# Will this change to a Trainium2 kernel pass its check?

The kernel runs 3 model parts in a row (internlm, longf, tinymoe) on the 8 cores of one Trainium2 chip. It is written with Tile and Bass and kept as a source tree under src/, which a build step joins into one file. The check builds it, runs it in the instruction-level simulator with the race detector on, and compares the outputs with a reference. The source before the change passes.

## The change

~~~diff
--- a/src/common/arena.py
+++ b/src/common/arena.py
@@ -9,16 +9,16 @@
 C = B + 38912
 LAST = C + 3 * PIECE
 assert LAST + 1152 <= 229344
-SLOTS = [A, B, A + PIECE, A + 2 * PIECE, R1 + 1664, R1 + 13952, C, B + PIECE, B + 2 * PIECE, R1 + 26240, C + PIECE, C + 2 * PIECE]
+SLOTS = [A, B, A + PIECE, A + 2 * PIECE, R1 + 1664, R1 + 13952, C, B + PIECE, B + 2 * PIECE, C + PIECE, C + 2 * PIECE, R1 + 26240]
 BANKS = {
     0: "x transposed (chunks 0..7); scores of units 6, 7 and 8; scores of longf units 12, 15; longf output, down and the sum of its parts; expert sum",
-    1: "x transposed (chunks 8..15); q/k transposed of tiles 3, 4; scores of unit 8; weights of unit 9; internlm output, the rest and tile 0; longf down; expert sum",
-    2: "q/k/v, even tiles; scores of unit 9; longf k of tile 0; weights of odd longf units; longf up; expert sum",
-    3: "q/k/v, odd tiles; scores of unit 9; longf q/v of tile 0; mix of odd longf units; longf up; gate, even",
-    4: "q/k transposed of tiles 0..2, weights of a unit transposed; x1 transposed; norms; up, even",
-    5: "scores, even units; internlm output for longf; longf k of tile 1; longf up; gate, odd; added slices",
-    6: "scores, odd units; internlm output for longf; longf q/v of tile 1; y0 turned back; longf down; up, odd",
-    7: "gates of the expert layer; mix of a unit; y0 of tile 0 turned back; longf down; rows of the expert layer (5 and 6 too); expert sum",
+    1: "x transposed (chunks 8..15); q/k transposed of tile 4; scores of unit 8; weights of unit 9; internlm output, the last tile for longf, tile 0 and the rest; longf down; expert sum",
+    2: "q/k/v, even tiles; scores of unit 9; longf k of the second tile; weights of odd longf units; longf up; y0 turned back; expert sum",
+    3: "q/k/v, odd tiles; internlm output for longf; scores of unit 9; longf q/v of the second tile; mix of odd longf units; longf up; y0 of tile 0 turned back; gate, even",
+    4: "q/k transposed of tiles 0..3, weights of a unit transposed; x1 transposed; norms; up, even",
+    5: "scores, even units; internlm output for longf; longf k of the first tile; longf up; gate, odd; added slices",
+    6: "scores, odd units; internlm output for longf; longf q/v of the first tile; longf down; up, odd",
+    7: "mix of a unit; gates of the expert layer; longf down; rows of the expert layer (5 and 6 too); expert sum",
 }
 class Places:
     def __init__(self, tensors):
--- a/src/internlm/deliver.py
+++ b/src/internlm/deliver.py
@@ -6,17 +6,18 @@
 def pe(k):
     pe, t, s = k.nc.tensor, k.t, k.s
     pe.wait_ge(s.yp, 2)
-    for n, (bank, rows, parts) in enumerate(((6, 128, [t.yT[:, j, b] for j in range(OWN) for b in range(BLOCKS)]), (7, FIRST, [t.yT0[:, b] for b in range(BLOCKS)]))):
+    pe.wait_ge(s.ge, 3)
+    for n, (bank, rows, parts) in enumerate(((2, 128, [t.yT[:, j, b] for j in range(OWN) for b in range(BLOCKS)]), (3, FIRST, [t.yT0[:, b] for b in range(BLOCKS)]))):
         for m, part in enumerate(parts):
             last = pe.transpose(k.bank16[bank][0:rows, 128 * m : 128 * m + 128], part, t.ident)
         last.then_inc(s.nt, 1)
 def act(k):
     a, t, s = k.nc.scalar, k.t, k.s
     a.wait_ge(s.nt, 1)
-    a.copy(t.yn.rearrange("t j n -> t (j n)"), k.bank16[6]).then_inc(s.nv, 1)
+    a.copy(t.yn.rearrange("t j n -> t (j n)"), k.bank16[2]).then_inc(s.nv, 1)
     a.wait_ge(s.x2s, X_OUT)
     a.wait_ge(s.nt, 2)
-    a.copy(t.yn0, k.bank16[7][0:FIRST, 0 : 128 * BLOCKS]).then_inc(s.nv, 1)
+    a.copy(t.yn0, k.bank16[3][0:FIRST, 0 : 128 * BLOCKS]).then_inc(s.nv, 1)
 def pool(k, ranks):
     g, t, s = k.nc.gpsimd, k.t, k.s
     for arm in g.switch_core_id(n=IDS):
--- a/src/longf/mlp.py
+++ b/src/longf/mlp.py
@@ -50,10 +50,11 @@
     if q == 0:
         if tile == 0:
             pe.wait_ge(s.xf, 1)
-            pe.wait_ge(s.ys, 2)
+            pe.wait_ge(s.ys, 3)
             k.stream.wait(pe, "bdown", "wd")
         else:
-            pe.wait_ge(s.nv, 2)
+            pe.wait_ge(s.me, FIRST_UNIT + UNITS)
+            pe.wait_ge(s.ex, FIRST_UNIT + UNITS)
         for lo, hi in parts:
             pe.matmul(y[:, lo:hi], t.quarter[32:33, :], t.rows[32:33, lo:hi], start=True, stop=False, skip_group_check=True)
     pe.wait_ge(s.ge, q + 1)
--- a/src/order/longf.py
+++ b/src/order/longf.py
@@ -25,44 +25,38 @@
 def pe(k):
     for u in (10, 11, 12):
         attend.scores_pe(k, u)
+    first.first_pe(k, 0, 1)
     attend.turn_pe(k, 10)
-    first.first_pe(k, 0, 1)
+    attend.scores_pe(k, 13)
     attend.turn_pe(k, 11)
     attend.mix_pe(k, 10)
+    attend.scores_pe(k, 14)
     first.first_pe(k, 1, 2)
     attend.turn_pe(k, 12)
     attend.mix_pe(k, 11)
-    first.first_pe(k, 2, 4)
+    attend.scores_pe(k, 15)
+    first.first_pe(k, 2, 3)
+    attend.turn_pe(k, 13)
     attend.mix_pe(k, 12)
-    for u in (13, 14, 15):
-        attend.scores_pe(k, u)
-    first.rest_begin_pe(k, False)
-    first.rest_pe(k, False, 2, 0, 4)
-    attend.turn_pe(k, 13)
-    first.rest_pe(k, False, 2, 4, 8)
+    first.first_pe(k, 3, 4)
     attend.turn_pe(k, 14)
     attend.mix_pe(k, 13)
-    first.rest_pe(k, False, 3, 0, 4)
     attend.turn_pe(k, 15)
     attend.mix_pe(k, 14)
-    first.rest_pe(k, False, 3, 4, 8)
     attend.mix_pe(k, 15)
 def act(k):
-    for step, u in zip("xxtxttxxtxtt", (10, 11, 10, 12, 11, 12, 13, 14, 13, 15, 14, 15)):
+    for step, u in zip("xxtxtxtxtxtt", (10, 11, 10, 12, 11, 13, 12, 14, 13, 15, 14, 15)):
         (attend.exp_act if step == "x" else attend.turned_act)(k, u)
 def dve(k):
     steps = {"m": attend.max_dve, "w": attend.weigh, "o": attend.mixed_dve}
-    for step, u in zip("mmwmwowoo", (10, 11, 10, 12, 11, 10, 12, 11, 12)):
+    for step, u in zip("mmwmwomwomwomwowoo", (10, 11, 10, 12, 11, 10, 13, 12, 11, 14, 13, 12, 15, 14, 13, 15, 14, 15)):
         steps[step](k, u)
     first.first_dve(k)
-    for step, u in zip("mmwmwowoo", (13, 14, 13, 15, 14, 13, 15, 14, 15)):
-        steps[step](k, u)
-    first.rest_dve(k, False)
     gates.diagonal_dve(k)
 def pool(k):
     for arm in k.nc.gpsimd.switch_core_id(n=IDS):
+        scatter.send(k, arm)
         gather.first_part(k, arm)
-        scatter.send(k, arm)
         gather.rest_part(k, arm)
 PROGRAMS = (sp, pool, pe, act, dve)
 
--- a/src/order/mlp.py
+++ b/src/order/mlp.py
@@ -14,18 +14,18 @@
     mplan.load_pieces(k, 6, 7)
     enter.sent_sp(k, (0, 1, 2))
 def pe(k):
+    output.begin_pe(k)
+    first.rest_begin_pe(k, False)
+    for b in (2, 3):
+        first.rest_pe(k, False, b, 0, 8)
+    gates.pe(k)
+    output.pe(k)
     first.rest_begin_pe(k, True)
-    first.rest_pe(k, True, 2, 0, 8)
-    gates.pe(k)
-    output.begin_pe(k)
-    first.rest_pe(k, True, 3, 0, 4)
-    output.pe(k)
-    first.rest_pe(k, True, 3, 4, 8)
     output.pair_pe(k)
-    warm.pe(k, 2, 5)
+    first.rest_pe(k, True, 2, 0, 4)
     mlp.turn_pe(k)
-    warm.pe(k, 4, 5)
-    deliver.pe(k)
+    first.rest_pe(k, True, 2, 4, 8)
+    first.rest_pe(k, True, 3, 0, 8)
     for q in range(3):
         mlp.up_pe(k, q)
     for tile in range(2):
@@ -40,12 +40,11 @@
         enter.pick_pe(k)
         enter.pair_pe(k)
         enter.spread_scale_pe(k)
-        warm.pe(k, 15, 5)
-    enter.idle_pe(k, 16, 5)
+    deliver.pe(k)
+    warm.pe(k, 8, 5)
 def act(k):
     output.act(k)
     k.nc.scalar.preload_act_table_set("gelu_apprx_tanh_and_others")
-    deliver.act(k)
     for q in range(3):
         mlp.gelu_act(k, q)
     k.nc.scalar.preload_act_table_set("natural_log_exp_and_others")
@@ -55,11 +54,13 @@
     for _ in enter.owners(k.nc.scalar):
         enter.squares_act(k)
         enter.rms_act(k)
+    deliver.act(k)
 def dve(k):
+    first.rest_dve(k, False)
     gates.dve(k)
     output.dve(k)
+    mlp.turned_dve(k)
     first.rest_dve(k, True)
-    mlp.turned_dve(k)
     output.rest_dve(k)
     for tile in range(2):
         parts.copy(k, tile, k.nc.vector)
@@ -70,11 +71,10 @@
         enter.scaled_dve(k)
 def pool(k):
     mlp.share_pool(k)
-    first.add_pool(k)
-    deliver.pool(k, range(4, 8))
     parts.pool(k, 0)
     parts.pool(k, 1)
+    first.add_pool(k)
     enter.pool(k)
-    deliver.pool(k, range(4))
+    deliver.pool(k, range(8))
 PROGRAMS = (sp, pool, pe, act, dve)
 
--- a/src/tinymoe/experts.py
+++ b/src/tinymoe/experts.py
@@ -7,7 +7,7 @@
     pe, t, s, j = k.nc.tensor, k.t, k.s, PIECES.index((kind, e))
     if j == 0:
         pe.wait_ge(s.hs, SOURCES)
-        pe.wait_ge(s.ge, 3)
+        pe.wait_ge(s.nv, 2)
     if e >= 2:
         pe.wait_ge(s.sl if kind == "gate" else s.hd, e - 1)
     w, acc = getattr(t, f"piece{j}"), rows(k, kind, e)
--- a/src/tinymoe/plan.py
+++ b/src/tinymoe/plan.py
@@ -24,7 +24,7 @@
     zone_a = [(s.tx, 2 * TILES), (s.sq, there(TILES - 1)), (s.acc, TILES)]
     units = [(s.pv, UNITS)]
     sends = [(s.nt, 2), (s.x1s, MIX_OUT), (s.x1ps, PART_OUT), (s.x2s, X_OUT)]
-    return [[(s.tx, 6), (s.sq, 9)], [], zone_a, zone_a, units, units, [(s.lo, 1)], [(s.oo, 3)], [(s.oo, 3)], sends, [(s.up, 3)], [(s.dn, 2), (s.yp, 2)]][j]
+    return [[(s.tx, 6), (s.sq, 9)], [], zone_a, zone_a, units, units, [(s.lo, 1)], [(s.oo, 3)], [(s.oo, 3)], [(s.up, 3)], [(s.dn, 2), (s.yp, 2)], sends][j]
 def small(k):
     parts = [(k.t.gt, k.ins["tinymoe_gates"][:]), (k.t.gm, k.ins["tinymoe_g_m"].rearrange("(p c) -> p c", c=CHUNKS))]
     return [(*k.stream.book(name, 1), *part) for name, part in zip(("gates", "gm"), parts)]
~~~

## Review

The diff moves deliver.pe and deliver.act behind the owners loops and changes waits on s.nv, s.ys, s.me, s.ex, s.ge and s.nt. Which lines of src increment or wait on these semaphores?

~~~text
$ grep -rnE 's\.(nv|ys|yp|nt|ge|me|ex|xf)\b' src
src/tinymoe/gates.py:16:    pe.wait_ge(s.me, FIRST_UNIT + UNITS)
src/tinymoe/experts.py:10:        pe.wait_ge(s.ge, 3)
src/tinymoe/plan.py:26:    sends = [(s.nt, 2), (s.x1s, MIX_OUT), (s.x1ps, PART_OUT), (s.x2s, X_OUT)]
src/tinymoe/plan.py:27:    return [[(s.tx, 6), (s.sq, 9)], [], zone_a, zone_a, units, units, [(s.lo, 1)], [(s.oo, 3)], [(s.oo, 3)], sends, [(s.up, 3)], [(s.dn, 2), (s.yp, 2)]][j]
src/tinymoe/enter.py:64:    pe.wait_ge(s.ge, 3)
src/internlm/output.py:44:    pe.wait_ge(s.ys, 2 if own else 1)
src/internlm/output.py:60:    dve.tensor_copy(t.own0, y[:, :, 0:FIRST]).then_inc(k.s.ys, 1)
src/internlm/output.py:64:    dve.tensor_copy(t.own if own else t.pf[:, :, 2:4], rest).then_inc(k.s.ys, 1)
src/internlm/output.py:68:    g.wait_ge(s.ys, 1)
src/internlm/output.py:69:    g.tensor_tensor(t.yT0, t.own0, t.pr0, ALU.add).then_inc(s.yp, 1)
src/internlm/output.py:71:    g.wait_ge(s.ys, 3)
src/internlm/output.py:72:    g.tensor_tensor(t.yT[:, :, 2:4], t.own, t.pr[:, :, 2:4], ALU.add).then_inc(s.yp, 1)
src/internlm/attend.py:20:        free += [(k.s.ex, u - 1)] if u >= GROUP else []
src/internlm/attend.py:22:        free += [(k.s.ve, TILES)] if g else [(k.s.ex, u)]
src/internlm/attend.py:34:    free = [(k.s.ex, 9)] if u == 9 else [(k.s.te, u), (k.s.ke, min(u // GROUP + 2, 4))]
src/internlm/attend.py:40:    free = [(k.s.ve, i + 1), *([(k.s.me, u)] if u else [])]
src/internlm/deliver.py:8:    pe.wait_ge(s.yp, 2)
src/internlm/deliver.py:12:        last.then_inc(s.nt, 1)
src/internlm/deliver.py:15:    a.wait_ge(s.nt, 1)
src/internlm/deliver.py:16:    a.copy(t.yn.rearrange("t j n -> t (j n)"), k.bank16[6]).then_inc(s.nv, 1)
src/internlm/deliver.py:18:    a.wait_ge(s.nt, 2)
src/internlm/deliver.py:19:    a.copy(t.yn0, k.bank16[7][0:FIRST, 0 : 128 * BLOCKS]).then_inc(s.nv, 1)
src/internlm/deliver.py:30:                g.wait_ge(s.nv, 1)
src/internlm/deliver.py:32:            g.wait_ge(s.nv, 2)
src/internlm/gather.py:6:    g.wait_ge(s.me, GROUP * (ORDER.index(i) + 1))
src/internlm/gather.py:21:    k.nc.gpsimd.wait_ge(k.s.ys, 1)
src/internlm/gather.py:25:    k.nc.gpsimd.wait_ge(k.s.ys, 2)
src/common/softmax.py:27:    act.activation(ring(k, "p", u, n), s[:, 0:n], ACT.Exp, bias=k.t.stat[:, u, 0:1], accum_out=k.t.stat[:, u, 1:2]).then_inc(k.s.ex, 1)
src/common/softmax.py:29:    k.nc.vector.wait_ge(k.s.ex, u + 1)
src/common/softmax.py:63:    copy(dst, mix).then_inc(k.s.me, 1)
src/order/attention.py:80:    output.next_pe(k, 0, 5, [(s.ex, 5)])
src/order/attention.py:82:    output.next_pe(k, 1, 6, [(s.ex, 6)])
src/order/attention.py:97:    lproject.pe(k, 1, 1, (s.ex, 10))
src/order/attention.py:102:    output.next_pe(k, 2, 5, [(s.ex, 5)])
src/order/attention.py:104:    output.next_pe(k, 3, 6, [(s.ex, 6)])
src/order/attention.py:120:    lproject.pe(k, 1, 0, (s.ex, 10))
src/longf/parts.py:27:    k.nc.tensor.wait_ge(k.s.xf, 2)
src/longf/output.py:10:    pe.wait_ge(s.ex, FIRST_UNIT + UNITS)
src/longf/output.py:38:    layernorm.scale_dve(k, 0, 1, k.t.x1, k.t.vec[:, 1]).then_inc(k.s.xf, 1)
src/longf/output.py:39:    k.nc.vector.wait_ge(k.s.xf, 1)
(51 lines in all)
~~~

The listing (40 of 51 lines) shows internlm/output.py lines 44 to 72 raising s.ys and s.yp and waiting on s.ys. From the hunk of src/order/mlp.py that reorders first.rest_pe: which banks do these parts use, and what does each wait on?

~~~text
$ cat -n src/internlm/output.py | sed -n '1,76p'
1	from src.common.matmul import accumulate
2	from src.common.types import ALU
3	from src.internlm.config import BLOCKS, FIRST, HEAD_CHUNKS, MIX_IN, OWN, PART_IN, TILE0, UNITS, block
4	def chunks(k, slot, b, tokens=slice(0, 128)):
5	    t = k.t
6	    return [(block(t.wo[:, c], b), t.mixT[:, slot, c // 2, c % 2, tokens]) for c in range(HEAD_CHUNKS)]
7	def next_pe(k, slot, bank, free):
8	    pe, t, s, own = k.nc.tensor, k.t, k.s, slot < OWN
9	    for sem, value in free:
10	        pe.wait_ge(sem, value)
11	    pe.wait_ge(getattr(s, f"x1t{slot}"), MIX_IN)
12	    for b in range(2):
13	        out = k.bank[bank][:, 128 * b : 128 * b + 128]
14	        if own:
15	            pe.matmul(out, block(t.xo[:, slot], b), t.ident, start=b == 0, stop=False, skip_group_check=True)
16	        last = accumulate(pe, out, chunks(k, slot, b), new=b == 0 and not own, done=not own)
17	    if not own:
18	        last.then_inc(s.pp, 1)
19	def add_pe(k, j, bank):
20	    k.nc.tensor.wait_ge(getattr(k.s, f"x1p{j}"), PART_IN)
21	    part = k.t.pr[:, j, 0:2].rearrange("p b t -> p (b t)")
22	    k.nc.tensor.matmul(k.bank[bank][:, 0:256], k.t.ident, part, start=False, stop=True, skip_group_check=True).then_inc(k.s.ob, 1)
23	def part_dve(k, j, bank):
24	    k.nc.vector.wait_ge(k.s.pp, j + 1)
25	    k.nc.vector.tensor_copy(k.t.pf[:, j, 0:2].rearrange("p b t -> p (b t)"), k.bank[bank][:, 0:256]).then_inc(k.s.pc, 1)
26	def next_dve(k, j, bank):
27	    k.nc.vector.wait_ge(k.s.ob, j + 1)
28	    k.nc.vector.tensor_copy(k.t.yT[:, j, 0:2].rearrange("p b t -> p (b t)"), k.bank[bank][:, 0:256]).then_inc(k.s.yb0, 1)
29	def first_pe(k, lo, hi):
30	    pe, t, s, y = k.nc.tensor, k.t, k.s, k.bank[1].rearrange("p (b t) -> p b t", b=BLOCKS)
31	    if lo == 0:
32	        pe.wait_ge(getattr(s, f"x1t{TILE0}"), MIX_IN)
33	        for sem, value in ((s.te, UNITS), (s.pc, 2), (s.yb0, 2)):
34	            pe.wait_ge(sem, value)
35	    for b in range(lo, hi):
36	        last = accumulate(pe, y[:, b], chunks(k, TILE0, b), new=b == 0, done=False)
37	        last = pe.matmul(y[:, b, 0:FIRST], block(t.xo0, b), t.ident[0:FIRST, 0:FIRST], start=False, stop=b == BLOCKS - 1, skip_group_check=True)
38	    if hi == BLOCKS:
39	        last.then_inc(s.oo, 1)
40	def rest_block(k, b):
41	    return k.bank[1][:, 256 * (b - 2) : 256 * (b - 1)]
42	def rest_begin_pe(k, own):
43	    pe, t, s = k.nc.tensor, k.t, k.s
44	    pe.wait_ge(s.ys, 2 if own else 1)
45	    for b in (2, 3) if own else ():
46	        for j in range(OWN):
47	            out = rest_block(k, b)[:, 128 * j : 128 * j + 128]
48	            pe.matmul(out, block(t.xo[:, j], b), t.ident, start=b == 2 and j == 0, stop=False, skip_group_check=True)
49	def rest_pe(k, own, b, first, end):
50	    t, tiles = k.t, slice(0, OWN) if own else slice(OWN, 2 * OWN)
51	    pairs = ((block(t.wo[:, c], b), t.mixT[:, tiles, c // 2, c % 2]) for c in range(first, end))
52	    new = not own and b == 2 and first == 0
53	    last = accumulate(k.nc.tensor, rest_block(k, b), pairs, new=new, done=end == HEAD_CHUNKS)
54	    if b == BLOCKS - 1 and end == HEAD_CHUNKS:
55	        last.then_inc(k.s.oo, 1)
56	def first_dve(k):
57	    dve, t, y = k.nc.vector, k.t, k.bank[1].rearrange("p (b t) -> p b t", b=BLOCKS)
58	    dve.wait_ge(k.s.oo, 1)
59	    dve.tensor_copy(t.pf0, y[:, :, FIRST:128])
60	    dve.tensor_copy(t.own0, y[:, :, 0:FIRST]).then_inc(k.s.ys, 1)
61	def rest_dve(k, own):
62	    dve, t, rest = k.nc.vector, k.t, k.bank[1].rearrange("p (b j t) -> p j b t", b=2, j=OWN)
63	    dve.wait_ge(k.s.oo, 3 if own else 2)
64	    dve.tensor_copy(t.own if own else t.pf[:, :, 2:4], rest).then_inc(k.s.ys, 1)
65	def add_pool(k):
66	    g, t, s = k.nc.gpsimd, k.t, k.s
67	    g.wait_ge(s.x1p2, PART_IN)
68	    g.wait_ge(s.ys, 1)
69	    g.tensor_tensor(t.yT0, t.own0, t.pr0, ALU.add).then_inc(s.yp, 1)
70	    g.wait_ge(s.x1p3, PART_IN)
71	    g.wait_ge(s.ys, 3)
72	    g.tensor_tensor(t.yT[:, :, 2:4], t.own, t.pr[:, :, 2:4], ALU.add).then_inc(s.yp, 1)
~~~

Lines 42 to 55 show rest_begin_pe for own waiting on s.ys 2; in lines 65 to 72 add_pool raises s.yp after s.ys 1 and again after s.ys 3. The diff regroups the pe, act, dve and pool programs around these calls. What is the full present order of each engine program in src/order/mlp.py?

~~~text
$ cat -n src/order/mlp.py | sed -n '1,80p'
1	from src.common import warm
2	from src.internlm import deliver
3	from src.internlm import output as first
4	from src.longf import finish, mlp, output, parts, plan, scatter
5	from src.tinymoe import enter, gates
6	from src.tinymoe import plan as mplan
7	def sp(k):
8	    scatter.out_sp(k)
9	    plan.load_rows(k, "wd", 4, 6)
10	    mplan.load_pieces(k, 2, 3)
11	    mlp.out_sp(k)
12	    mplan.load_pieces(k, 3, 6)
13	    parts.out_sp(k)
14	    mplan.load_pieces(k, 6, 7)
15	    enter.sent_sp(k, (0, 1, 2))
16	def pe(k):
17	    first.rest_begin_pe(k, True)
18	    first.rest_pe(k, True, 2, 0, 8)
19	    gates.pe(k)
20	    output.begin_pe(k)
21	    first.rest_pe(k, True, 3, 0, 4)
22	    output.pe(k)
23	    first.rest_pe(k, True, 3, 4, 8)
24	    output.pair_pe(k)
25	    warm.pe(k, 2, 5)
26	    mlp.turn_pe(k)
27	    warm.pe(k, 4, 5)
28	    deliver.pe(k)
29	    for q in range(3):
30	        mlp.up_pe(k, q)
31	    for tile in range(2):
32	        for q in range(3):
33	            mlp.down_pe(k, tile, q)
34	    parts.begin_pe(k)
35	    warm.pe(k, 3, 5)
36	    parts.add_pe(k)
37	    finish.pe(k)
38	    for _ in enter.owners(k.nc.tensor):
39	        warm.pe(k, 4, 5)
40	        enter.pick_pe(k)
41	        enter.pair_pe(k)
42	        enter.spread_scale_pe(k)
43	        warm.pe(k, 15, 5)
44	    enter.idle_pe(k, 16, 5)
45	def act(k):
46	    output.act(k)
47	    k.nc.scalar.preload_act_table_set("gelu_apprx_tanh_and_others")
48	    deliver.act(k)
49	    for q in range(3):
50	        mlp.gelu_act(k, q)
51	    k.nc.scalar.preload_act_table_set("natural_log_exp_and_others")
52	    for tile in range(2):
53	        parts.copy(k, tile, k.nc.scalar)
54	    finish.act(k)
55	    for _ in enter.owners(k.nc.scalar):
56	        enter.squares_act(k)
57	        enter.rms_act(k)
58	def dve(k):
59	    gates.dve(k)
60	    output.dve(k)
61	    first.rest_dve(k, True)
62	    mlp.turned_dve(k)
63	    output.rest_dve(k)
64	    for tile in range(2):
65	        parts.copy(k, tile, k.nc.vector)
66	    finish.dve(k)
67	    for _ in enter.owners(k.nc.vector):
68	        enter.picked_dve(k)
69	        enter.scale_dve(k)
70	        enter.scaled_dve(k)
71	def pool(k):
72	    mlp.share_pool(k)
73	    first.add_pool(k)
74	    deliver.pool(k, range(4, 8))
75	    parts.pool(k, 0)
76	    parts.pool(k, 1)
77	    enter.pool(k)
78	    deliver.pool(k, range(4))
79	PROGRAMS = (sp, pool, pe, act, dve)
~~~

Lines 38 to 44 show the owners loop, with warm.pe(k, 15, 5) in it and enter.idle_pe(k, 16, 5) behind it; the diff drops both and moves deliver.pe from line 28 to behind the loop. enter.py line 64 waits on s.ge. Which banks do pick_pe, pair_pe, spread_scale_pe and idle_pe write, which waits do they hold, and who reads those banks?

~~~text
$ cat -n src/tinymoe/enter.py | sed -n '1,80p'
1	from src.common import root, warm
2	from src.common.consts import REP
3	from src.common.exchange import send_all
4	from src.common.routes import IDS, NEAR, order, rank
5	from src.common.types import ACT, ALU
6	from src.tinymoe.config import CHUNKS, HALF, ROWS, ROWS_IN, SOURCES
7	def owners(engine):
8	    for arm in engine.switch_core_id(n=IDS):
9	        if rank(arm) < SOURCES:
10	            yield arm
11	def idle_pe(k, count, bank):
12	    for arm in k.nc.tensor.switch_core_id(n=IDS):
13	        warm.pe(k, 0 if rank(arm) < SOURCES else count, bank)
14	def squares_act(k):
15	    k.nc.scalar.wait_ge(k.s.yb, 1)
16	    k.nc.scalar.activation(k.t.xn, k.t.y1b, ACT.Square, accum_out=k.t.ln[:, 4:5]).then_inc(k.s.rq, 1)
17	def pair_pe(k):
18	    k.nc.tensor.wait_ge(k.s.rq, 1)
19	    k.nc.tensor.wait_ge(k.s.yb, 1)
20	    k.nc.tensor.matmul(k.bank[4][:, 388:389], k.t.pair, k.t.ln[:, 4:5], start=True, stop=True).then_inc(k.s.rq, 1)
21	def rms_act(k):
22	    t, rq = k.t, k.s.rq
23	    k.nc.scalar.wait_ge(rq, 2)
24	    root.act(k, rq, 2, k.bank[4][:, 388:389], t.ln[:, 5:6], t.ln[:, 6:7], 1.0 / HALF, t.eps6)
25	def pick_pe(k):
26	    pe, t = k.nc.tensor, k.t
27	    pe.wait_ge(k.s.dd, 2)
28	    pe.wait_ge(k.s.yb, 1)
29	    columns = t.y1b.rearrange("r (q c) -> r c q", c=CHUNKS)
30	    for c in range(CHUNKS):
31	        for h in range(2):
32	            out = k.bank[7][32 * h : 32 * h + 32, ROWS * c : ROWS * c + ROWS]
33	            last = pe.matmul(out, columns[:, c], t.pick[:, ROWS * h : ROWS * h + ROWS], start=True, stop=True, skip_group_check=True)
34	    last.then_inc(k.s.hp, 1)
35	def scale_dve(k):
36	    k.nc.vector.wait_ge(k.s.rq, 4)
37	    k.nc.vector.tensor_scalar(k.t.pickr, k.t.pick[0:64, 0:ROWS], k.t.ln[0:64, 6:7], None, ALU.mult).then_inc(k.s.xs, 1)
38	def scales(k):
39	    return k.bank[4][0:64, 392 : 392 + ROWS]
40	def spread_scale_pe(k):
41	    k.nc.tensor.wait_ge(k.s.xs, 1)
42	    k.nc.tensor.matmul(scales(k), k.t.onesf, k.t.pickr, start=True, stop=True).then_inc(k.s.hp, 1)
43	    k.nc.tensor.wait_ge(k.s.hw, 2)
44	def picked_dve(k):
45	    k.nc.vector.wait_ge(k.s.hp, 1)
46	    k.nc.vector.tensor_copy(k.t.picked.rearrange("p c t -> p (c t)"), k.bank[7][0:64, 0 : ROWS * CHUNKS]).then_inc(k.s.hw, 1)
47	def scaled_dve(k):
48	    k.nc.vector.wait_ge(k.s.hw, 1)
49	    k.nc.vector.wait_ge(k.s.hp, 2)
50	    k.nc.vector.tensor_tensor(k.t.hown, k.t.picked, scales(k).unsqueeze(1).to_broadcast([64, CHUNKS, ROWS]), ALU.mult).then_inc(k.s.hw, 1)
51	def sent_sp(k, cores):
52	    for arm in k.nc.sync.switch_core_id(n=IDS):
53	        if rank(arm) in cores:
54	            k.nc.sync.wait_ge(k.s.hw, 2)
55	def pool(k):
56	    g, t, s = k.nc.gpsimd, k.t, k.s
57	    for arm in g.switch_core_id(n=IDS):
58	        if rank(arm) < SOURCES:
59	            g.wait_ge(s.hw, 2)
60	            send_all(g, arm, {peer: [(t.hx[:, rank(arm)], t.hown, 0)] for peer in order(rank(arm))}, getattr(s, f"x5r{rank(arm)}"), s.x5s, NEAR)
61	def spread_pe(k):
62	    pe, t, s = k.nc.tensor, k.t, k.s
63	    pe.wait_ge(s.con, REP)
64	    pe.wait_ge(s.ge, 3)
65	    pe.wait_ge(s.dc, 2)
66	    pe.wait_ge(s.dd, 2)
67	    for r in range(SOURCES):
68	        pe.wait_ge(getattr(s, f"x5r{r}"), ROWS_IN)
69	        pe.matmul(k.bank[5 + r][:, 0 : ROWS * CHUNKS], t.rep[0:64, :], t.hx[:, r], start=True, stop=True).then_inc(s.hr, 1)
70	def gain_dve(k):
71	    dve, t = k.nc.vector, k.t
72	    k.stream.wait(dve, "gm")
73	    for r in range(SOURCES):
74	        dve.wait_ge(k.s.hr, r + 1)
75	        rows = k.bank[5 + r][:, 0 : ROWS * CHUNKS].rearrange("p (c t) -> p c t", c=CHUNKS)
76	        dve.tensor_tensor(t.h[:, r], rows, t.gm.unsqueeze(2).to_broadcast([128, CHUNKS, ROWS]), ALU.mult).then_inc(k.s.hs, 1)
~~~

spread_pe (lines 61 to 69) writes bank 5 onward and waits on s.ge, s.dc and s.dd; idle_pe only repeats warm.pe, and picks in bank 7 end under s.hw. In deliver.act a wait on s.x2s stands between the two copies. Does deliver.pool, now for range(8), reach X_OUT before it needs s.nv 2?

~~~text
$ cat -n src/internlm/deliver.py | sed -n '1,50p'
1	from src.common.exchange import send
2	from src.common.routes import CORES, EIGHT, IDS, rank, to_any
3	from src.internlm.config import BLOCKS, FIRST, MATES, MIX_OUT, OWN, PART_OUT, columns_of, tile_of
4	from src.longf.config import X_OUT
5	SENDS = 2 * (OWN + 1)
6	def pe(k):
7	    pe, t, s = k.nc.tensor, k.t, k.s
8	    pe.wait_ge(s.yp, 2)
9	    for n, (bank, rows, parts) in enumerate(((6, 128, [t.yT[:, j, b] for j in range(OWN) for b in range(BLOCKS)]), (7, FIRST, [t.yT0[:, b] for b in range(BLOCKS)]))):
10	        for m, part in enumerate(parts):
11	            last = pe.transpose(k.bank16[bank][0:rows, 128 * m : 128 * m + 128], part, t.ident)
12	        last.then_inc(s.nt, 1)
13	def act(k):
14	    a, t, s = k.nc.scalar, k.t, k.s
15	    a.wait_ge(s.nt, 1)
16	    a.copy(t.yn.rearrange("t j n -> t (j n)"), k.bank16[6]).then_inc(s.nv, 1)
17	    a.wait_ge(s.x2s, X_OUT)
18	    a.wait_ge(s.nt, 2)
19	    a.copy(t.yn0, k.bank16[7][0:FIRST, 0 : 128 * BLOCKS]).then_inc(s.nv, 1)
20	def pool(k, ranks):
21	    g, t, s = k.nc.gpsimd, k.t, k.s
22	    for arm in g.switch_core_id(n=IDS):
23	        me = rank(arm)
24	        if me not in ranks:
25	            continue
26	        die = me // MATES
27	        for lo, at, n in columns_of(me):
28	            for j in range(OWN):
29	                row = 128 * tile_of(die, j)
30	                g.wait_ge(s.nv, 1)
31	                send(g, to_any(arm, 0), t.y0[row : row + 128, lo : lo + n], t.yn[:, j, at : at + n], s.y0r, s.y0s)
32	            g.wait_ge(s.nv, 2)
33	            send(g, to_any(arm, 0), t.y0[FIRST * die : FIRST * die + FIRST, lo : lo + n], t.yn0[:, at : at + n], s.y0r, s.y0s)
34	def arrived_sp(k):
35	    sp, s = k.nc.sync, k.s
36	    sp.wait_ge(s.x1s, MIX_OUT)
37	    sp.wait_ge(s.x1ps, PART_OUT)
38	    sp.wait_ge(s.y0s, EIGHT * SENDS)
39	    for arm in sp.switch_core_id(n=IDS):
40	        if rank(arm) == 0:
41	            sp.wait_ge(s.y0r, EIGHT * CORES * SENDS)
42	    sp.clobber_nop([sp.lower_ap(k.t.y0)])
43	    sp.nop().then_inc(s.y0d, 1)
44	def rest_sp(k):
45	    for arm in k.nc.sync.switch_core_id(n=IDS):
46	        if rank(arm) == 0:
47	            k.nc.sync.wait_ge(k.s.pa, 2)
~~~

deliver.pool waits on s.nv and no send on s.x2s stands there, so the X_OUT that deliver.act awaits must come from elsewhere (open). Moved hazards: t.yT and t.own live longer in SBUF, t.yn is written later; slots of pieces 9, 10, 11 permuted; banks 2 and 3 reused. Which bases and SLOTS does src/common/arena.py give?

~~~text
$ cat -n src/common/arena.py | sed -n '1,80p'
1	from src.common.types import BF, F32
2	CONST = 16512
3	R1 = CONST + 3136
4	R2 = R1 + 43904
5	R4 = R2 + 41504
6	A = R4 + 10336
7	PIECE = 12288
8	B = A + 3 * PIECE
9	C = B + 38912
10	LAST = C + 3 * PIECE
11	assert LAST + 1152 <= 229344
12	SLOTS = [A, B, A + PIECE, A + 2 * PIECE, R1 + 1664, R1 + 13952, C, B + PIECE, B + 2 * PIECE, R1 + 26240, C + PIECE, C + 2 * PIECE]
13	BANKS = {
14	    0: "x transposed (chunks 0..7); scores of units 6, 7 and 8; scores of longf units 12, 15; longf output, down and the sum of its parts; expert sum",
15	    1: "x transposed (chunks 8..15); q/k transposed of tiles 3, 4; scores of unit 8; weights of unit 9; internlm output, the rest and tile 0; longf down; expert sum",
16	    2: "q/k/v, even tiles; scores of unit 9; longf k of tile 0; weights of odd longf units; longf up; expert sum",
17	    3: "q/k/v, odd tiles; scores of unit 9; longf q/v of tile 0; mix of odd longf units; longf up; gate, even",
18	    4: "q/k transposed of tiles 0..2, weights of a unit transposed; x1 transposed; norms; up, even",
19	    5: "scores, even units; internlm output for longf; longf k of tile 1; longf up; gate, odd; added slices",
20	    6: "scores, odd units; internlm output for longf; longf q/v of tile 1; y0 turned back; longf down; up, odd",
21	    7: "gates of the expert layer; mix of a unit; y0 of tile 0 turned back; longf down; rows of the expert layer (5 and 6 too); expert sum",
22	}
23	class Places:
24	    def __init__(self, tensors):
25	        self.tensors, self.used = tensors, set()
26	    def __getattr__(self, name):
27	        self.used.add(name)
28	        return self.tensors[name]
29	def place(nc, places):
30	    return Places({n: nc.alloc_sbuf_tensor_at(n, list(shape), dtype, offset=at)[:] for n, (at, shape, dtype) in places.items()})
31	def banks(nc):
32	    every = nc.alloc_psum_tensor("banks", [128, 8, 512], F32)
33	    return [every[:, b] for b in range(8)], [every[:, b].bitcast(BF) for b in range(8)], every[:]
~~~

arena.py lines 2 to 12 gave the bases and SLOTS, not the tiles: piece 9 moves to C + PIECE, piece 10 to C + 2 * PIECE, piece 11 to R1 + 26240. Where do entries relative to R1, C or LAST and the tiles yT, yn, own, pr, pf lie?

~~~text
$ grep -rnE '\((R1|C|LAST|B|R2|R4)( \+ [^,]*)?, \(|"(yn|yn0|yT|yT0|own|own0|pr|pr0|pf|pf0|wo|mixT|xo|xo0)":' src
src/tinymoe/plan.py:9:    "h": (R1 + 41600, (128, 3, 12, 32), BF), "y2": (R2 + 28288, (96, 1536), BF), "part": (R2 + 3712, (128, 12, 96), BF),
src/tinymoe/plan.py:10:    "sg": (R2 + 19072, (128, 2, 4, 96), F32), "hid3": (R2 + 12928, (128, 2, 4, 96), BF),
src/tinymoe/plan.py:11:    "got": (R4, (128, 8, 96), BF), "goth": (R4 + 1536, (64, 8, 96), BF), "gm": (R4 + 6400, (128, 12), BF), "gt": (R4 + 6432, (96, 5), BF),
src/tinymoe/plan.py:12:    "gtf": (R4 + 6464, (96, 5), F32), "gb": (R4 + 6496, (128, 5, 96), F32), "xn": (R4 + 8416, (128, 384), BF), "hown": (R4 + 9184, (64, 12, 32), BF), "hx": (R2 + 32128, (64, 3, 12, 32), BF),
src/tinymoe/plan.py:13:    "tb": (R4 + 9952, (96, 192), BF), "onesf": (LAST, (64, 64), F32), "pickr": (LAST + 256, (64, 32), F32), "picked": (LAST + 384, (64, 12, 32), BF), "diag": (R2 + 19072, (96, 5, 96), BF),
src/internlm/plan.py:7:    "gain": (R1, (128, 16), BF), "cs": (R1 + 32, (128, 2, 5, 64), BF), "ssq": (R1 + 1312, (128, 8), F32), "rms": (R1 + 1344, (128, 8), F32),
src/internlm/plan.py:8:    "lnv": (R1 + 1376, (128, 8), F32), "stat": (R1 + 1408, (128, 16, 4), F32), "rot": (R1 + 1664, (128, 2, 4, 3, 64), F32),
src/internlm/plan.py:9:    "qk": (R1 + 7808, (128, 2, 3, 128), BF), "qkT": (R1 + 9344, (128, 3, 640), BF), "v": (R1 + 13184, (128, 5, 128), BF), "hT": (R1 + 14464, (128, 2, 16, 128), BF),
src/internlm/plan.py:10:    "p": (R1 + 22656, (128, 2, 640), BF), "pn": (R1 + 25216, (128, 2, 640), BF), "pT": (R1 + 27776, (128, 2, 640), BF),
src/internlm/plan.py:11:    "mine": (R1 + 30336, (128, 5, 256), BF), "xo": (R1 + 32896, (128, 2, 512), BF), "xo0": (R1 + 34944, (64, 512), BF),
src/internlm/plan.py:12:    "yT": (R1 + 36992, (128, 2, 4, 128), BF), "yT0": (R1 + 39040, (128, 4, 64), BF), "yn": (R1 + 39552, (128, 2, 512), BF), "yn0": (R1 + 38528, (64, 512), BF),
src/internlm/plan.py:13:    "junk": (R4, (128, 2048), BF),
src/internlm/plan.py:15:    "wo": (W, (128, 8, 512), BF), "mixT": (W + 8192, (128, 5, 4, 2, 128), BF),
src/internlm/plan.py:16:    "pf": (B + 3 * PIECE, (128, 2, 4, 128), BF), "pr": (R4 + 4096, (128, 2, 4, 128), BF), "pf0": (R1 + 35968, (128, 4, 64), BF), "pr0": (R1 + 36480, (128, 4, 64), BF),
src/internlm/plan.py:17:    "own": (C + 34560, (128, 2, 2, 128), F32), "own0": (R1 + 26240, (128, 4, 64), F32),
src/longf/plan.py:6:    "q": (R2, (128, 2, 256), BF), "kk": (R2 + 1024, (128, 2, 384), BF), "vv": (R2 + 2560, (128, 3, 192), BF),
src/longf/plan.py:7:    "lx": (R2 + 3712, (128, 2, 6, 128), BF), "p2": (R2 + 6784, (128, 2, 384), BF), "lown": (R2 + 8320, (128, 6, 64), BF), "lmix": (R2 + 9088, (64, 3, 256), BF),
src/longf/plan.py:8:    "mixo": (R2 + 10624, (128, 6, 64), BF), "tmp": (R2 + 11392, (128, 384), F32), "x1": (R2 + 12928, (128, 384), F32),
src/longf/plan.py:9:    "x1b": (R2 + 14464, (128, 384), BF), "x1T": (R2 + 15232, (128, 3, 2, 64), BF), "xg": (R2 + 16000, (128, 4, 3, 2, 64), BF), "hid": (R2 + 19072, (128, 6, 256), BF),
src/longf/plan.py:10:    "part2": (R2 + 22144, (128, 2, 768), BF), "w3": (R2 + 22144, (128, 6, 128), BF), "pn2": (R2 + 25216, (128, 2, 384), BF), "pT2": (R2 + 26752, (128, 2, 384), BF), "got2": (R2 + 28288, (128, 4, 384), BF), "x1l": (R2 + 31360, (128, 384), BF),
src/longf/plan.py:11:    "y1b": (R2 + 34432, (128, 384), BF), "rows": (R2 + 35200, (128, 1536), BF), "vec": (R2 + 38272, (128, 4, 384), BF),
src/longf/plan.py:12:    "bn": (R2 + 41408, (128, 6), F32), "mv": (R2 + 41440, (128, 2), F32),
src/longf/plan.py:13:    "ln": (R2 + 41472, (128, 8), F32),
src/longf/plan.py:14:    "wq2": (C, (128, 6, 192), BF), "wk2": (C + 2304, (128, 6, 192), BF), "wv2": (C + 4608, (128, 6, 192), BF), "wo2": (C + 6912, (128, 6, 768), BF),
src/longf/plan.py:15:    "wu": (C + 16128, (128, 6, 768), BF), "wd": (C + 25344, (128, 6, 768), BF),
~~~

src/longf/plan.py and src/internlm/plan.py place wu at C + 16128, wd at C + 25344 and own at C + 34560; yn, yn0 lie from R1 + 38528 on, where slot R1 + 26240 ends. The order/longf.py hunk interleaves scores 13 to 15 with turns and mixes: which banks and waits do they take in src/longf/attend.py?

~~~text
$ cat -n src/longf/attend.py | sed -n '1,70p'
1	from src.common import softmax
2	from src.common.consts import RANKED
3	from src.longf.config import FIRST_UNIT, HALO, HEADS
4	def where(u):
5	    t, h = divmod(u - FIRST_UNIT, HEADS)
6	    return t, h, 256 + 128 * t
7	def scores_bank(k, u):
8	    return k.bank[(5, 6, 0)[(u - FIRST_UNIT) % 3]]
9	def scores_pe(k, u):
10	    t, h, n = where(u)
11	    if u == FIRST_UNIT:
12	        free = [(k.s.ld, 2), (k.s.la, 2), (k.s.con, RANKED)]
13	    else:
14	        free = {1: [], 2: [(k.s.ex, FIRST_UNIT)]}.get(u - FIRST_UNIT, [(k.s.ex, u - 2)])
15	    if u == FIRST_UNIT + HEADS:
16	        free = [*free, (k.s.x2h, HALO)]
17	    rows, b = slice(64 * (h % 2), 64 * (h % 2) + 64), h // 2
18	    masks = [(k.t.near, 128)] if t == 0 else [(k.t.far, 0), (k.t.near, 256)]
19	    softmax.scores_pe(k, u, scores_bank(k, u), [(k.t.q[rows, b, 128 * t : 128 * t + 128], k.t.kk[rows, b, 0:n], 0)], masks, free)
20	def max_dve(k, u):
21	    softmax.max_dve(k, u, scores_bank(k, u), where(u)[2])
22	def exp_act(k, u):
23	    softmax.exp_act(k, u, scores_bank(k, u), where(u)[2])
24	def weigh(k, u):
25	    softmax.weigh(k, u, where(u)[2])
26	def turn_pe(k, u):
27	    softmax.turn_pe(k, u, where(u)[2], k.bank16[4 - 2 * (u % 2)], [(k.s.te, u - 1)])
28	def turned_act(k, u):
29	    softmax.turned(k, u, where(u)[2], k.bank16[4 - 2 * (u % 2)], k.nc.scalar)
30	def mix_bank(k, u):
31	    return k.bank[7 - 4 * (u % 2)][0:64, 0:128]
32	def mix_pe(k, u):
33	    t, h, n = where(u)
34	    free = [(k.s.me, max(u - 1, FIRST_UNIT))]
35	    softmax.mix_pe(k, u, mix_bank(k, u), [k.t.vv[:, j, 64 * h : 64 * h + 64] for j in range(n // 128)], free)
36	def mixed_dve(k, u):
37	    t, h, n = where(u)
38	    softmax.mixed(k, u, mix_bank(k, u), k.t.lmix[:, h, 128 * t : 128 * t + 128], k.nc.vector)
~~~

Lines 14 and 27 to 34 close the unit order: scores 13, 14, 15 reuse banks 5, 6, 0 after s.ex 11, 12, 13, turns wait on s.te u-1 and mixes on s.me max(u-1, FIRST_UNIT). The src/order/mlp.py hunk puts output.begin_pe before rest_begin_pe: which banks, waits and readers does src/longf/output.py hold?

~~~text
$ cat -n src/longf/output.py | sed -n '1,60p'
1	from src.common import layernorm
2	from src.common.consts import PAIR
3	from src.common.types import ALU
4	from src.longf.config import CHUNKS, FIRST_UNIT, HALF, HEADS, MIX_IN, QUARTER, UNITS
5	def rows(k):
6	    return [k.bank[0][64 * h : 64 * h + 64, 0:HALF] for h in range(2)]
7	def begin_pe(k):
8	    pe, t, s, y = k.nc.tensor, k.t, k.s, rows(k)
9	    k.stream.wait(pe, "bo", "wo2")
10	    pe.wait_ge(s.ex, FIRST_UNIT + UNITS)
11	    pe.wait_ge(s.con, PAIR)
12	    pe.wait_ge(s.xl, 1)
13	    for h in range(2):
14	        pe.matmul(y[h], t.ones[0:1, 0:64], t.rows[0:1, 768 + HALF * h : 768 + HALF * h + HALF], start=True, stop=False, skip_group_check=True)
15	    for h in range(2):
16	        columns = y[h].rearrange("t (a n) -> t a n", n=QUARTER)
17	        for out, c in ((columns[:, 0, 0:128], 2 * h), (columns[:, 1, 0:128], 2 * h + 1), (columns[:, :, 128:QUARTER], 4 + h)):
18	            pe.matmul(out, t.lown[:, c], t.ident, start=False, stop=False, skip_group_check=True)
19	def pe(k):
20	    pe, t, s, y = k.nc.tensor, k.t, k.s, rows(k)
21	    for c in range(CHUNKS):
22	        for core in {2 * c // HEADS, (2 * c + 1) // HEADS}:
23	            pe.wait_ge(getattr(s, f"x3r{core}"), MIX_IN)
24	        for h in range(2):
25	            last = pe.matmul(y[h], t.mixo[:, c], t.wo2[:, c, HALF * h : HALF * h + HALF], start=False, stop=c == CHUNKS - 1, skip_group_check=True)
26	    last.then_inc(s.lo, 1)
27	def pair_pe(k):
28	    layernorm.pair_pe(k, 0)
29	def dve(k):
30	    dve, t, s, y = k.nc.vector, k.t, k.s, k.bank[0][:, 0:HALF]
31	    k.stream.wait(dve, "vec")
32	    dve.wait_ge(s.lo, 1)
33	    layernorm.stats_dve(k, 0, y)
34	    layernorm.spread_dve(k, 0)
35	    layernorm.centre_dve(k, y, t.vec[:, 0])
36	    layernorm.scale_dve(k, 0, 1, t.x1b, t.vec[:, 1]).then_inc(s.xb, 1)
37	def rest_dve(k):
38	    layernorm.scale_dve(k, 0, 1, k.t.x1, k.t.vec[:, 1]).then_inc(k.s.xf, 1)
39	    k.nc.vector.wait_ge(k.s.xf, 1)
40	    k.nc.vector.tensor_tensor(k.t.x1l, k.t.x1, k.t.x1b, ALU.subtract).then_inc(k.s.xf, 1)
41	def act(k):
42	    layernorm.deviation_act(k, 0)
~~~

Longf output takes bank 0 and waits on s.ex for all units, and output.rest_dve raises s.xf behind gates.dve on the vector engine. From the experts.py hunk, where the PE wait becomes s.nv 2, and from piece 11 waiting on sends: what stands first on each engine in src/order/experts.py?

~~~text
$ cat -n src/order/experts.py | sed -n '1,75p'
1	from src.common import warm
2	from src.internlm import deliver
3	from src.longf import finish
4	from src.tinymoe import down, enter, experts, plan, reduce
5	def sp(k):
6	    plan.load_pieces(k, 7, 15)
7	def pe(k):
8	    enter.spread_pe(k)
9	    warm.pe(k, 2, 2)
10	    for e in range(5):
11	        experts.pe(k, "gate", e)
12	        experts.pe(k, "up", e)
13	        if e:
14	            down.pe(k, e - 1)
15	    down.pe(k, 4)
16	    warm.pe(k, 7, 3)
17	    reduce.sum_pe(k)
18	def act(k):
19	    k.nc.scalar.preload_act_table_set("silu_and_others")
20	    for e in range(5):
21	        experts.silu_act(k, e)
22	    for n in (1, 3):
23	        reduce.copy(k, n, k.nc.scalar)
24	def dve(k):
25	    enter.gain_dve(k)
26	    for e in range(5):
27	        experts.hidden_dve(k, e)
28	    for n in (0, 2):
29	        reduce.copy(k, n, k.nc.vector)
30	    reduce.sum_dve(k)
31	def pool(k):
32	    finish.pool(k)
33	    reduce.scatter_pool(k)
34	    reduce.finish_pool(k)
35	PROGRAMS = (sp, pool, pe, act, dve)
36	ARRIVAL, LAST = (deliver.arrived_sp,), (deliver.rest_sp, finish.arrived_sp)
~~~

The wait on s.nv 2 stands in experts.pe, yet line 9 runs warm.pe(k, 2, 2) before it, right behind spread_pe, whose waits do not name s.nv. deliver.act copies t.yn from bank 2 as moved. From that call: does src/common/warm.py write the bank, which columns, and with any wait?

~~~text
$ cat -n src/common/warm.py | sed -n '1,30p'
1	def ones_pe(k, count, bank):
2	    k.nc.tensor.wait_ge(k.s.con, 1)
3	    rows = k.t.ones.unsqueeze(1).to_broadcast([128, 4, 128])
4	    for _ in range(count):
5	        k.nc.tensor.matmul(k.bank[bank], k.t.ones, rows, start=True, stop=True)
6	def pe(k, count, bank):
7	    rows = k.t.ident.unsqueeze(1).to_broadcast([128, 4, 128])
8	    for _ in range(count):
9	        k.nc.tensor.matmul(k.bank[bank], k.t.ident, rows, start=True, stop=True)
~~~

warm.py lines 6 to 9 write the whole bank with no wait, so warm.pe(k, 2, 2) may overwrite bank 2 before the copy unless a wait of spread_pe covers s.nv. From lines 65 and 66 of enter.py: who raises s.dc and s.dd in src/longf, and which banks do the longf files name?

~~~text
$ grep -rnE '\b(dc|dd)\b|bank(16)?\[|every|wait_ge\(s\.(ys|nv|xf|xb|me|ge)' src/longf
src/longf/parts.py:10:    (engine.tensor_copy if dve else engine.copy)(k.t.part2[:, tile, lo:hi], output_of(k, tile)[:, lo:hi]).then_inc(k.s.dc if dve else k.s.dd, 1)
src/longf/parts.py:14:        g.wait_ge(s.dc, tile + 1)
src/longf/parts.py:15:        g.wait_ge(s.dd, tile + 1)
src/longf/parts.py:22:    k.nc.sync.wait_ge(k.s.dc, 2)
src/longf/parts.py:24:    return k.bank[0][:, 0:HALF]
src/longf/parts.py:26:    k.nc.tensor.wait_ge(k.s.dc, 1)
src/longf/output.py:6:    return [k.bank[0][64 * h : 64 * h + 64, 0:HALF] for h in range(2)]
src/longf/output.py:30:    dve, t, s, y = k.nc.vector, k.t, k.s, k.bank[0][:, 0:HALF]
src/longf/mlp.py:10:    pe.wait_ge(s.xb, 1)
src/longf/mlp.py:12:        last = pe.transpose(k.bank16[4][:, 128 * c : 128 * c + 128], k.t.x1b[:, 128 * c : 128 * c + 128], k.t.ident)
src/longf/mlp.py:16:    k.nc.vector.tensor_copy(k.t.x1T.rearrange("p c h t -> p (c h t)"), k.bank16[4][:, 0:HALF]).then_inc(k.s.xv, 1)
src/longf/mlp.py:27:    pe, t, s, acc = k.nc.tensor, k.t, k.s, k.bank[ROWS[q]]
src/longf/mlp.py:30:        pe.wait_ge(s.me, FIRST_UNIT + UNITS)
src/longf/mlp.py:44:    k.nc.scalar.activation(k.t.hid[:, 2 * q : 2 * q + 2].rearrange("p f t -> p (f t)"), k.bank[ROWS[q]], ACT.Gelu_apprx_tanh).then_inc(k.s.ge, 1)
src/longf/mlp.py:46:    return k.every[:, 6 * tile : 6 * tile + 2].rearrange("p b n -> p (b n)")[:, 0:768]
src/longf/mlp.py:52:            pe.wait_ge(s.xf, 1)
src/longf/mlp.py:53:            pe.wait_ge(s.ys, 2)
src/longf/mlp.py:56:            pe.wait_ge(s.nv, 2)
src/longf/mlp.py:59:    pe.wait_ge(s.ge, q + 1)
src/longf/project.py:17:    kacc, qacc = k.bank[KBANK[n]], k.bank[QBANK[n]]
src/longf/project.py:31:    dve, t, acc = k.nc.vector, k.t, k.bank[KBANK[n]]
src/longf/project.py:38:    a, t, acc = k.nc.scalar, k.t, k.bank[QBANK[n]]
src/longf/plan.py:17:LOCAL = "lk lq ld la xl wj lo st pr rs ct xb xf xt xv up ge dn dc dd zz yb".split()
src/longf/attend.py:8:    return k.bank[(5, 6, 0)[(u - FIRST_UNIT) % 3]]
src/longf/attend.py:27:    softmax.turn_pe(k, u, where(u)[2], k.bank16[4 - 2 * (u % 2)], [(k.s.te, u - 1)])
src/longf/attend.py:29:    softmax.turned(k, u, where(u)[2], k.bank16[4 - 2 * (u % 2)], k.nc.scalar)
src/longf/attend.py:31:    return k.bank[7 - 4 * (u % 2)][0:64, 0:128]
src/longf/scatter.py:6:    g.wait_ge(s.me, FIRST_UNIT + UNITS)
~~~

The listing shows s.dc and s.dd raised in src/longf/parts.py line 10 by copies of down; the one that raises s.dd now stands ahead of deliver.act on the scalar engine, and no wait of spread_pe names s.nv. Of the hazards, the bank 2 overwrite likely fires; x1p and x2s senders and src/longf/finish.py stay unread. Does the check report the race on bank 2?

## Verdict

1. The change moves deliver.pe and deliver.act behind the owners loop, from banks 6 and 7 to banks 2 and 3, reorders the units and permutes SLOTS with their waits.
2. Units: attend.py lines 14, 27 and 34 free score, turn and mix banks; the new engine orders advance without a cycle. Closed for these banks.
3. Memory: piece 9 (wu) waits on s.up 3, piece 10 (wd, own) on s.dn 2 and s.yp 2, piece 11 (own0, yT) on s.nt 2. yn and yn0 lie past its end. Closed.
4. Down: bank 1 is guarded by s.ys 3; gates.dve precedes the s.xf 1 that down awaits. Closed on the vector order.
5. Bank 2: deliver.act copies the whole of bank16[2] to t.yn, then raises s.nv. Before, this copy read bank 6 far earlier, and mlp.down_pe waited on s.nv 2.
6. Now the PE runs deliver.pe, warm.pe(k, 8, 5), spread_pe and warm.pe(k, 2, 2) (order/experts.py line 9). warm.py lines 6 to 9 overwrite the whole bank without a wait. The new wait on s.nv 2 in experts.pe comes after it.
7. spread_pe waits on s.con, s.ge, s.dc, s.dd and x5r. s.dd comes from parts.copy, ahead of deliver.act; x5r comes from enter.pool, ahead of deliver.pool. None follows the copy, so PE write and scalar read of bank 2 are unordered.
8. Still open: the senders behind x1p and x2s, and finish.py. The bank 2 race weighs most.

Forecast: data race.

## The check

~~~text
tile_stack_internlm_longf_tinymoe.py: 44 modules, 1844 lines
E   concourse.bass_interp.WorkerRaceCondition: Worker process crashed during simulation: 1 (exit code 1), 4 (exit code 1)
E   Worker 1 raised bass_rust.PsumBankConflict: PSUM bank conflict (core 0): PE WRITE(banks) and the earlier Activation READ(banks) both use PSUM bank 2, partitions 0-31, and nothing orders them: the earlier instruction is Activation instruction #82 and engine PE is only synchronized with Activation instructions through #81. Two engines may not access one 2048-byte PSUM bank within the same 32-partition quadrant at the same time, reads included and whether or not their bytes overlap (here partitions 0-127 on Activation and 0-127 on PE): the bank is one single-ported RAM per partition and the hardware does not arbitrate. On trn2 the NEFF runs to completion and NRT reports TRAINIUM_NC_ERROR_TYPE_PSUM_COLLISION (NRT_EXEC_COMPLETED_WITH_ERR, code 1004), a colliding read can return corrupted data and a colliding Activation or DVE write is mostly dropped; measured for every pairing of a PE write, an Activation read or write and a DVE read or write in one block, clean across quadrants and across banks. Order the two with a semaphore wait, or put them on different banks. (neuron-cc's schedul
E   Prior Instruction I-52653 : ACT TensorCopy wait:S[nt]>=1 out=[dt.bfloat16@timed_kernel/yn_126_set:[[1024, 128], [1, 1024]]] in=[dt.bfloat16@banks_set+2048:[[8192, 128], [1, 1024]]]  update:S[nv]++1 layer=timed_kernel
E   Current Instruction I-56125 :  PE Matmult out=[dt.float32@banks_set+1024:[[4096, 128], [1, 512]]] in=[dt.bfloat16@timed_kernel/ident_94_set:[[128, 128], [0, 4], [1, 128]], dt.bfloat16@timed_kernel/ident_94_set:[[128, 128], [1, 128]]] start_tensor_calc=True stop_tensor_calc=True tile_size=(128, 128) tile_position=(0, 0)  layer=timed_kernel
E   Prior READ AP: PhysicalAccessPattern(ap=[[8192, 128], [1, 1024]], offset=2048, dtype=dt.bfloat16, dynamic_ap_info=None, memref='banks', memsetref='banks_set', shape_register=None, bass_ap=None)
E   Current WRITE AP: PhysicalAccessPattern(ap=[[4096, 128], [1, 512]], offset=1024, dtype=dt.float32, dynamic_ap_info=None, memref='banks', memsetref='banks_set', shape_register=None, bass_ap=None)
E   Prior Instruction Traceback:
E     File "test_sim_stack_internlm_longf_tinymoe.py", line 1161, in test_tile_stack_internlm_longf_tinymoe
E       _rtest()
E     File "test_sim_stack_internlm_longf_tinymoe.py", line 867, in test_tile_stack_internlm_longf_tinymoe
E       _ret = tile_stack_internlm_longf_tinymoe_kernel(tc, ins, outs)
E     File "src/main.py:45, in tile_stack_internlm_longf_tinymoe_kernel
E       section(k, name, programs, begun and getattr(k.s, begun), {n: getattr(k.s, sem) for n, sem in outputs.items()})
E     File "src/main.py:25, in section
E       program(k)
E     File "src/order/mlp.py:57, in order_mlp__act
E       internlm_deliver__act(k)
E     File "src/internlm/deliver.py:17, in internlm_deliver__act
E       a.copy(t.yn.rearrange("t j n -> t (j n)"), k.bank16[2]).then_inc(s.nv, 1)
E   Current Instruction Traceback:
E     File "test_sim_stack_internlm_longf_tinymoe.py", line 1161, in test_tile_stack_internlm_longf_tinymoe
E       _rtest()
E     File "test_sim_stack_internlm_longf_tinymoe.py", line 867, in test_tile_stack_internlm_longf_tinymoe
E       _ret = tile_stack_internlm_longf_tinymoe_kernel(tc, ins, outs)
E     File "src/main.py:45, in tile_stack_internlm_longf_tinymoe_kernel
E       section(k, name, programs, begun and getattr(k.s, begun), {n: getattr(k.s, sem) for n, sem in outputs.items()})
E     File "src/main.py:25, in section
E       program(k)
E     File "src/order/experts.py:9, in order_experts__pe
E       common_warm__pe(k, 2, 2)
E     File "src/common/warm.py:9, in common_warm__pe
E       k.nc.tensor.matmul(k.bank[bank], k.t.ident, rows, start=True, stop=True)
E   (The other workers' errors are in this exception's `raised`, and on stderr.)
1 failed
~~~

## Finding the cause

The output answers the question: the bank 2 conflict is the one forecast, on worker 1, between deliver.py line 17 and experts.py line 9 through warm.py line 9. Worker 4 also raised. Does check.log show the pair of worker 4?

~~~text
$ grep -rnE 'Worker [0-9]+ raised|PsumBankConflict|RaceCondition|Current Instruction I-|Prior Instruction I-' check.log
134:E   concourse.bass_interp.WorkerRaceCondition: Worker process crashed during simulation: 1 (exit code 1), 4 (exit code 1)
135:E   Worker 1 raised bass_rust.PsumBankConflict: PSUM bank conflict (core 0): PE WRITE(banks) and the earlier Activation READ(banks) both use PSUM bank 2, partitions 0-31, and nothing orders them: the earlier instruction is Activation instruction #82 and engine PE is only synchronized with Activation instructions th
137:E   Prior Instruction I-52653 : ACT TensorCopy wait:S[nt]>=1 out=[dt.bfloat16@timed_kernel/yn_126_set:[[1024, 128], [1, 1024]]] in=[dt.bfloat16@banks_set+2048:[[8192, 128], [1, 1024]]]  update:S[nv]++1 layer=timed_kernel
138:E   Current Instruction I-56125 :  PE Matmult out=[dt.float32@banks_set+1024:[[4096, 128], [1, 512]]] in=[dt.bfloat16@timed_kernel/ident_94_set:[[128, 128], [0, 4], [1, 128]], dt.bfloat16@timed_kernel/ident_94_set:[[128, 128], [1, 128]]] start_tensor_calc=True stop_tensor_calc=True tile_size=(128, 128) tile_positio
~~~

The message asks for a semaphore wait or different banks. Bank 1 holds a part of longf down of tile 0, which parts.py line 10 copies. Which lines of src name bank 1, the expert sum banks or other warm calls?

~~~text
$ grep -rnE 'bank(16)?\[1\]|bank(16)?\[\(|k\.every|warm\.pe|warm\.ones_pe|output_of|bank\[[A-Z]|BANKS? =|SUMS? =|_bank\(k' src
src/tinymoe/down.py:2:BANK = (0, 1, 2, 7)
src/tinymoe/down.py:4:    return k.bank[BANK[g]][:, 0 : 3 * TOKENS]
src/tinymoe/experts.py:3:BANK = {"gate": (3, 5), "up": (4, 6)}
src/tinymoe/experts.py:5:    return k.bank[BANK[kind][e % 2]][:, 0 : BLOCKS * TOKENS]
src/tinymoe/enter.py:13:        warm.pe(k, 0 if rank(arm) < SOURCES else count, bank)
src/main.py:27:            done[begun, 1] = [k.every, *(k.t.tensors[n] for n in sorted(k.t.used - set(outputs)))]
src/main.py:34:    k.bank, k.bank16, k.every = arena.banks(nc)
src/internlm/output.py:30:    pe, t, s, y = k.nc.tensor, k.t, k.s, k.bank[1].rearrange("p (b t) -> p b t", b=BLOCKS)
src/internlm/output.py:41:    return k.bank[1][:, 256 * (b - 2) : 256 * (b - 1)]
src/internlm/output.py:57:    dve, t, y = k.nc.vector, k.t, k.bank[1].rearrange("p (b t) -> p b t", b=BLOCKS)
src/internlm/output.py:62:    dve, t, rest = k.nc.vector, k.t, k.bank[1].rearrange("p (b j t) -> p j b t", b=2, j=OWN)
src/internlm/attend.py:9:    two = k.every[:, 0:2] if g == 0 else k.every[:, 2:4]
src/common/arena.py:13:BANKS = {
src/order/experts.py:9:    warm.pe(k, 2, 2)
src/order/experts.py:16:    warm.pe(k, 7, 3)
src/order/mlp.py:35:    warm.pe(k, 3, 5)
src/order/mlp.py:39:        warm.pe(k, 4, 5)
src/order/mlp.py:44:    warm.pe(k, 8, 5)
src/order/attention.py:25:    warm.ones_pe(k, 8, 6)
src/order/attention.py:27:    warm.ones_pe(k, 14, 6)
src/order/attention.py:29:    warm.ones_pe(k, 3, 6)
src/order/attention.py:31:    warm.ones_pe(k, 4, 6)
src/longf/parts.py:5:from src.longf.mlp import output_of
src/longf/parts.py:10:    (engine.tensor_copy if dve else engine.copy)(k.t.part2[:, tile, lo:hi], output_of(k, tile)[:, lo:hi]).then_inc(k.s.dc if dve else k.s.dd, 1)
src/longf/mlp.py:27:    pe, t, s, acc = k.nc.tensor, k.t, k.s, k.bank[ROWS[q]]
src/longf/mlp.py:44:    k.nc.scalar.activation(k.t.hid[:, 2 * q : 2 * q + 2].rearrange("p f t -> p (f t)"), k.bank[ROWS[q]], ACT.Gelu_apprx_tanh).then_inc(k.s.ge, 1)
src/longf/mlp.py:45:def output_of(k, tile):
src/longf/mlp.py:46:    return k.every[:, 6 * tile : 6 * tile + 2].rearrange("p b n -> p (b n)")[:, 0:768]
src/longf/mlp.py:48:    pe, t, s, y = k.nc.tensor, k.t, k.s, output_of(k, tile)
src/longf/project.py:4:KBANK, QBANK = (5, 2), (6, 3)
src/longf/project.py:17:    kacc, qacc = k.bank[KBANK[n]], k.bank[QBANK[n]]
src/longf/project.py:31:    dve, t, acc = k.nc.vector, k.t, k.bank[KBANK[n]]
src/longf/project.py:38:    a, t, acc = k.nc.scalar, k.t, k.bank[QBANK[n]]
src/longf/attend.py:7:def scores_bank(k, u):
src/longf/attend.py:8:    return k.bank[(5, 6, 0)[(u - FIRST_UNIT) % 3]]
src/longf/attend.py:19:    softmax.scores_pe(k, u, scores_bank(k, u), [(k.t.q[rows, b, 128 * t : 128 * t + 128], k.t.kk[rows, b, 0:n], 0)], masks, free)
src/longf/attend.py:21:    softmax.max_dve(k, u, scores_bank(k, u), where(u)[2])
src/longf/attend.py:23:    softmax.exp_act(k, u, scores_bank(k, u), where(u)[2])
src/longf/attend.py:30:def mix_bank(k, u):
src/longf/attend.py:35:    softmax.mix_pe(k, u, mix_bank(k, u), [k.t.vv[:, j, 64 * h : 64 * h + 64] for j in range(n // 128)], free)
(41 lines in all)
~~~

The listing of check.log shows the pair on core 0 alone; the pair of worker 4 is not printed. The bank list shows parts.py copying tile 0 of down, which output_of spreads over banks 0 and 1. Do both copies of that tile raise s.dc and s.dd that spread_pe awaits, and does add_pe touch bank 1?

~~~text
$ cat -n src/longf/parts.py | sed -n '1,45p'
1	from src.common.matmul import accumulate
2	from src.common.exchange import send_all
3	from src.common.routes import IDS, order, rank
4	from src.longf.config import HALF, MATES, PART_IN
5	from src.longf.mlp import output_of
6	def copy(k, tile, engine):
7	    engine.wait_ge(k.s.dn, tile + 1)
8	    dve = engine is k.nc.vector
9	    lo, hi = (0, 512) if dve else (512, 768)
10	    (engine.tensor_copy if dve else engine.copy)(k.t.part2[:, tile, lo:hi], output_of(k, tile)[:, lo:hi]).then_inc(k.s.dc if dve else k.s.dd, 1)
11	def pool(k, tile):
12	    g, t, s = k.nc.gpsimd, k.t, k.s
13	    for arm in g.switch_core_id(n=IDS):
14	        g.wait_ge(s.dc, tile + 1)
15	        g.wait_ge(s.dd, tile + 1)
16	        me, moves = rank(arm), {}
17	        for peer in (p for p in order(me)[::2] if p % MATES // 2 == tile):
18	            rows = slice(64 * (peer % 2), 64 * (peer % 2) + 64)
19	            moves[peer] = [(t.got2[64 * h : 64 * h + 64, me % MATES], t.part2[rows, tile, HALF * h : HALF * h + HALF], 64 * h) for h in range(2)]
20	        send_all(g, arm, moves, getattr(s, f"x4b{me % MATES}"), s.x4bs)
21	def out_sp(k):
22	    k.nc.sync.wait_ge(k.s.dc, 2)
23	def summed(k):
24	    return k.bank[0][:, 0:HALF]
25	def begin_pe(k):
26	    k.nc.tensor.wait_ge(k.s.dc, 1)
27	    k.nc.tensor.wait_ge(k.s.xf, 2)
28	    accumulate(k.nc.tensor, summed(k), ((k.t.ident, x) for x in (k.t.x1b, k.t.x1l)), done=False)
29	def add_pe(k):
30	    for r in range(MATES):
31	        k.nc.tensor.wait_ge(getattr(k.s, f"x4b{r}"), PART_IN)
32	        last = accumulate(k.nc.tensor, summed(k), [(k.t.ident, k.t.got2[:, r])], new=False, done=r == MATES - 1)
33	    last.then_inc(k.s.zz, 1)
~~~

parts.py line 10 answers the question: columns 0 to 511 raise s.dc and columns 512 to 767 raise s.dd, and add_pe writes bank 0, so bank 1 is read out when spread_pe passes s.dc 2 and s.dd 2. Does moving the two warming matmuls from bank 2 to bank 1 pass the check?

The message names a PSUM bank 2 conflict between the scalar copy of deliver.py line 17 (bank16[2] to t.yn) and the PE matmul of warm.py line 9, called as warm.pe(k, 2, 2) in src/order/experts.py line 9. The change moved the turned y0 to bank 2 and put deliver.pe and deliver.act behind the owners loop. The PE goes on through warm.pe(k, 8, 5) and spread_pe, whose waits on s.dc, s.dd and x5r come from work that does not wait for the copy, and then overwrites bank 2. The wait on s.nv 2 follows only in experts.pe. Bank 1 is free there: spread_pe has waited for s.dc 2 and s.dd 2, raised by the copies of longf down (parts.py line 10), and add_pe uses bank 0.

~~~diff
--- a/src/order/experts.py
+++ b/src/order/experts.py
@@ -6,7 +6,7 @@
     plan.load_pieces(k, 7, 15)
 def pe(k):
     enter.spread_pe(k)
-    warm.pe(k, 2, 2)
+    warm.pe(k, 2, 1)
     for e in range(5):
         experts.pe(k, "gate", e)
         experts.pe(k, "up", e)
~~~

The check likely passes. The warming matmuls write bank 1 after its copies are done, the PE keeps its order with the expert sums that down.py later places there, and the copy from bank 2 is covered by s.nv 2 before the experts' first matmul.

~~~text
tile_stack_internlm_longf_tinymoe.py: 44 modules, 1844 lines
Relative error of output 0 in the simulator: 3.482e-03
Relative error of output 1 in the simulator: 5.737e-03
Relative error of output 2 in the simulator: 6.971e-03
1 passed
~~~

## Why

The change moved the turned y0 to PSUM banks 2 and 3, and deliver.pe and deliver.act behind the owners loops in src/order/mlp.py. deliver.act copies bank 2 to t.yn and raises s.nv. In src/order/experts.py, warm.pe(k, 2, 2) overwrites that bank ahead of the wait on s.nv 2 in experts.pe, and no wait in spread_pe names s.nv. The check reported PsumBankConflict between this copy and this matmul on core 0; the pair of worker 4 is not printed. With only the warming call moved to bank 1, the check passed; a wait on s.nv before the call was not tried.

In these runs the warming matmuls behind spread_pe failed on a bank whose copy raised a semaphore the PE awaited only later, and held on a bank whose last reader raised a semaphore that spread_pe awaits.

Read before the verdict: src/internlm/output.py:1-76, src/order/mlp.py:1-80, src/tinymoe/enter.py:1-80, src/internlm/deliver.py:1-50, src/common/arena.py:1-80, src/longf/attend.py:1-70, src/longf/output.py:1-60, src/order/experts.py:1-75, src/common/warm.py:1-30.
